# Will this change to a Trainium2 kernel pass its check?

The kernel runs 4 model parts in a row (eva02, gmlpl, whispd, pythia410) on the 8 cores of one Trainium2 chip. It is written with Tile and Bass and kept as a source tree under src/, which a build step joins into one file. The check builds it, runs it in the instruction-level simulator with the race detector on, and compares the outputs with a reference. The source before the change passes.

## The change

~~~diff
--- a/src/common/consts.py
+++ b/src/common/consts.py
@@ -20,7 +20,7 @@
         gp.memset(self.minus[:], -1.0)
         gp.memset(self.half[:], -0.5)
     def warm(self, kit):
-        kit.nc.scalar.activation(kit.small.tile([1, 1], FP32, name="warm")[:], self.ones[0:1, 0:1], ACT.Ln)
+        kit.nc.scalar.activation(kit.small.tile([1, 1], FP32, name="warm")[:], self.ones[0:1, 0:1], ACT.Exp)
     def load(self, kit, dma):
         eye = np.eye(P, dtype=np.float32)
         turn = np.zeros((P, P), np.float32)
--- a/src/eva02/attend.py
+++ b/src/eva02/attend.py
@@ -1,73 +1,55 @@
-from src.common import softmax
 from src.common.arena import Banks, Ring
-from src.common.dims import ACT, ALU, FP32
+from src.common.dims import ACT, ALU, AX, BF16, FP32
 from src.common.interleave import Work
+from src.common.matmul import copy_out
 from src.eva02.config import HD, KT, N
 def run(kit, part):
-    nc, x = kit.nc, part.name
-    first, turns, width, st, ob = part.banks
-    scores, turned, outs = Banks(kit.arena, first, turns, width), Banks(kit.arena, st[0], len(st)), Banks(kit.arena, ob[0], len(ob))
-    pts = Ring(kit.arena, f"eva02.pt.{x}", 2)
-    for p0, n, tiles in part.groups:
-        diag = kit.arena.fresh(f"eva02.diag.{x}")
-        yield from maxima(kit, part, scores, width, diag, tiles)
-        out = outs.take([128, 2, n], FP32, "mix")
-        before = None
-        for heads in ((0,), (1,)) if part.apart else ((0, 1),):
-            for kt in range(KT):
-                ps = turned.take([128, len(heads), n], FP32, "scoreT")
-                transposed(kit, ps, diag, tiles, heads, kt)
-                pt = pts.take()
-                nc.scalar.activation(pt[:, : len(heads), :n], ps[:], ACT.Exp, scale=0.125)
-                if before:
-                    weighted(kit, out, *before, n)
-                before = (pt, heads, kt)
-                yield Work(0.45 * len(heads))
-        weighted(kit, out, *before, n)
-        ln, inv = kit.buf(f"eva02.ln.{x}"), kit.buf(f"eva02.inv.{x}")
-        nc.scalar.activation(ln[:, :n], out[:, 1, :], ACT.Ln)
-        nc.scalar.activation(inv[:, :n], ln[:, :n], ACT.Exp, scale=-1.0)
-        mixT = kit.buf(f"eva02.mixT.{x}")
-        nc.vector.tensor_tensor(out=mixT[:, p0 : p0 + n], in0=out[:, 0, :], in1=inv[:, :n], op=ALU.mult)
-        yield Work(0.5)
+    x = part.name
+    scores, turned, outs = (Banks(kit.arena, *b) for b in part.banks)
+    rings = {n: Ring(kit.arena, f"eva02.{n}.{x}", 2) for n in ("p", "pT")}
+    units = [(t0, rows, h) for t0, rows in part.tiles for h in range(2)]
+    peak, soft, flat, out = {}, {}, {}, {}
+    for u in range(len(units) + 2):
+        if u < len(units):
+            peak[u] = maximum(kit, scores, *units[u])
+        if u >= 1 and u - 1 < len(units):
+            soft[u - 1] = weights(kit, rings["p"], *peak.pop(u - 1), units[u - 1][1])
+        if u >= 1 and u - 1 < len(units):
+            flat[u - 1] = turn(kit, turned, rings["pT"], soft.pop(u - 1), units[u - 1][1], "act" if part.shared and u % 2 else "dve")
+        if u >= 2:
+            t0, rows, h = units[u - 2]
+            out[t0] = out.get(t0) or outs.take([128, rows], FP32, "mix")
+            weighted(kit, out[t0], flat.pop(u - 2), rows, h)
+            if h == 1:
+                at = part.place(t0)
+                copy_out(kit, "act", kit.buf(f"eva02.mixT.{x}")[:, at : at + rows], out.pop(t0)[:])
+        yield Work(1.2)
     at = 0
     for _, own, row in part.pieces:
-        kit.wires.scatter(kit.buf(f"eva02.mixall.{x}")[:, :, row : row + own], mixT[:, at : at + 8 * own], "R p (S j) -> S p R j", j=own)
+        mixT = kit.buf(f"eva02.mixT.{x}")[:, at : at + 8 * own]
+        kit.wires.scatter(kit.buf(f"eva02.mixall.{x}")[:, :, row : row + own], mixT, "R p (S j) -> S p R j", j=own)
         at += 8 * own
-def maxima(kit, part, banks, width, diag, tiles):
-    order = [(ti, h) for h in range(2) for ti in range(len(tiles))] if part.apart else [(ti, h) for ti in range(len(tiles)) for h in range(2)]
-    late = None
-    for ti, h in order:
-        t0, rows = tiles[ti]
-        mx = maximum(kit, banks, width, t0, rows, h)
-        if late:
-            softmax.diagonal(kit, *late)
-        late = (diag[:rows, ti, h, :rows], mx, rows)
-        yield Work(0.5)
-    softmax.diagonal(kit, *late)
-def maximum(kit, banks, width, t0, rows, h):
-    head = slice(HD * h, HD * h + HD)
-    lhsT, kT = kit.buf("eva02.qz")[head, h, t0 : t0 + rows], kit.buf("eva02.kT")
-    parts = []
-    for k0, n in ((0, N),) if width > 1 else ((0, 320), (320, 320)):
-        ps = banks.take([rows, 512 * width], FP32, "score")
-        for a in range(0, n, 512):
-            b = min(n, a + 512)
-            kit.nc.tensor.matmul(ps[:, a:b], lhsT, kT[head, k0 + a : k0 + b], start=True, stop=True)
-        parts.append(ps[:, :n])
-    return softmax.row_maxima(kit, parts, rows)
-def transposed(kit, ps, diag, tiles, heads, kt):
-    nc, at, hs = kit.nc, 0, slice(heads[0], heads[-1] + 1)
-    for ti, (t0, rows) in enumerate(tiles):
-        here = ps[:, :, at : at + rows]
-        qz = kit.buf("eva02.qz")[:, hs, t0 : t0 + rows]
-        nc.tensor.matmul(here, kit.buf("eva02.kT")[:, 128 * kt : 128 * kt + 128], qz, start=at == 0, stop=False, skip_group_check=True)
-        nc.tensor.matmul(here, kit.consts.minus[:rows, :], diag[:rows, ti, hs, :rows], start=False, stop=True, skip_group_check=True)
-        at += rows
-def weighted(kit, out, pt, heads, kt, n):
-    nc, v = kit.nc, kit.buf("eva02.v")
-    for i, h in enumerate(heads):
-        at = slice(HD * h, HD * h + HD)
-        nc.tensor.matmul(out[at, 0, :], v[:, kt, at], pt[:, i, :n], start=kt == 0, stop=kt == KT - 1, skip_group_check=True)
-        nc.tensor.matmul(out[at, 1, :], kit.consts.ones[:, :HD], pt[:, i, :n], start=False, stop=kt == KT - 1, skip_group_check=True)
+def maximum(kit, banks, t0, rows, h):
+    head, kT = slice(HD * h, HD * h + HD), kit.buf("eva02.kT")
+    ps, mx = banks.take([rows, 1024], FP32, "score"), kit.small.tile([128, 1], FP32, name="row_max")
+    for a, b in ((0, 512), (512, N)):
+        kit.nc.tensor.matmul(ps[:, a:b], kit.buf("eva02.qT")[head, t0 : t0 + rows], kT[head, a:b], start=True, stop=True)
+    kit.nc.vector.tensor_reduce(out=mx[:rows], in_=ps[:, :N], axis=AX.X, op=ALU.max, negate=True)
+    return ps, mx
+def weights(kit, ring, ps, mx, rows):
+    nc, p, sums = kit.nc, ring.take(), kit.small.tile([128, 2], FP32, name="row_sum")
+    nc.scalar.activation(p[:rows], ps[:, :N], ACT.Exp, bias=mx[:rows], accum_out=sums[:rows, 0:1])
+    nc.vector.reciprocal(sums[:rows, 1:2], sums[:rows, 0:1])
+    nc.vector.tensor_scalar(out=p[:rows], in0=p[:rows], scalar1=sums[:rows, 1:2], scalar2=None, op0=ALU.mult)
+    return p
+def turn(kit, banks, ring, p, rows, engine):
+    ps, pT = banks.take([128, KT, rows], BF16, "pT"), ring.take()
+    for kt in range(KT):
+        kit.nc.tensor.transpose(ps[:, kt, :], p[:rows, 128 * kt : 128 * kt + 128], kit.consts.ident[:rows, :rows])
+    copy_out(kit, engine, pT[:, :, :rows], ps[:])
+    return pT
+def weighted(kit, out, pT, rows, h):
+    at, v = slice(HD * h, HD * h + HD), kit.buf("eva02.v")
+    for kt in range(KT):
+        kit.nc.tensor.matmul(out[at, :], v[:, kt, at], pT[:, kt, :rows], start=kt == 0, stop=kt == KT - 1)
 
--- a/src/eva02/boot.py
+++ b/src/eva02/boot.py
@@ -2,9 +2,6 @@
 from src.common.matmul import chain
 from src.eva02.config import CH, HT, KT, PARTS
 def blanks(kit):
-    qz = kit.buf("eva02.qz")
-    kit.nc.gpsimd.memset(qz[64:, 0, :], 0.0)
-    kit.nc.gpsimd.memset(qz[:64, 1, :], 0.0)
     for part in PARTS:
         for t in range(HT):
             kit.nc.gpsimd.memset(kit.buf(f"eva02.hidall.{part.name}#{t}")[:, :, part.own :], 1.0)
@@ -13,7 +10,7 @@
     for i in range(2):
         for t in range(KT):
             wider = out[:, i, t, :].rearrange("p (h f e) -> p h f e", h=2, e=2)
-            kit.nc.gpsimd.tensor_copy(wider, cs[:, t, i, :].unsqueeze(1).unsqueeze(3).to_broadcast([128, 2, 32, 2]))
+            kit.nc.gpsimd.tensor_copy(wider, cs[:, i, t, :].unsqueeze(1).unsqueeze(3).to_broadcast([128, 2, 32, 2]))
 def angles(kit):
     for i in range(2):
         wide = kit.arena.bank(2 + 2 * i, [128, 1024], FP32, "angle")
--- a/src/eva02/config.py
+++ b/src/eva02/config.py
@@ -12,8 +12,8 @@
     name: str
     own: int
     pieces: tuple
-    groups: tuple
-    apart: bool
+    tiles: tuple
+    shared: bool
     banks: tuple
     @property
     def n(self):
@@ -25,14 +25,7 @@
                 return at + token - t0
             at += 8 * n
         raise ValueError(token)
-PART_B = Part("b", 24, ((128, 24, 0),), ((0, 192, ((128, 96), (224, 96))),), True, (0, 2, 2, (4, 5), (6,)))
-PART_R = Part(
-    "r",
-    56,
-    ((320, 40, 0), (0, 16, 40)),
-    ((0, 256, ((320, 128), (448, 128))), (256, 192, ((576, 64), (0, 128)))),
-    False,
-    (5, 1, 1, (6,), (7,)),
-)
+PART_B = Part("b", 24, ((128, 24, 0),), ((128, 96), (224, 96)), True, ((0, 2, 2), (4, 2, 1), (6, 2, 1)))
+PART_R = Part("r", 56, ((320, 40, 0), (0, 16, 40)), ((320, 128), (448, 128), (576, 64), (0, 128)), False, ((4, 1, 2), (6, 1, 1), (7, 1, 1)))
 PARTS = (PART_B, PART_R)
 
--- a/src/eva02/load.py
+++ b/src/eva02/load.py
@@ -7,7 +7,7 @@
     for i in range(KT):
         load(sp, [f"eva02.x#{i}"], [(kit.buf(f"eva02.x#{i}")[:], ins["eva02_x"][128 * i : 128 * i + 128, :])])
     kit.consts.load(kit, act)
-    load(act, ["eva02.cs"], [(cs[:, :, i, :], ins[f"eva02_{key}"].rearrange("(p t) f -> p t f", t=KT)) for i, key in enumerate(("cos", "sin"))])
+    load(act, ["eva02.cs"], [(cs[:, i], ins[f"eva02_{key}"].rearrange("(p t) f -> p t f", t=KT)) for i, key in enumerate(("cos", "sin"))])
     for key in "kvq":
         load(act, ["eva02.w" + key], [(kit.buf("eva02.w" + key)[:], ins[f"eva02_w_{key}"].rearrange("(p c) n -> p c n", c=CH))])
     load(sp, ["eva02.first.cols"], FIRST.moves(kit))
--- a/src/eva02/plan.py
+++ b/src/eva02/plan.py
@@ -9,7 +9,7 @@
 BLOCKS = [(f"eva02.{n}", f"eva02_{n}", HT, HP, plain) for n in ("b_gate", "b_up")] + [(f"eva02.{n}", f"eva02_{n}", HCH, HP, plain) for n in ("g_hid", "b_hid")]
 def bufs():
     one = [
-        ("cs", (P, KT, 2, 32), BF16, "boot", "e.qkv"),
+        ("cs", (P, 2, KT, 32), BF16, "boot", "e.qkv"),
         ("spread", (P, 2, KT, P), BF16, "boot", "e.qkv"),
         *((f"w{n}", (P, CH, P), BF16, "boot", "e.qkv") for n in "qkv"),
         ("wf", (P, CH, 3, P), BF16, "boot", "e.qkv"),
@@ -18,7 +18,7 @@
         ("sinT", (P, N), BF16, "boot", "e.qkv"),
         ("bqkv", (1, 3, P), BF16, "boot", "e.qkv"),
         ("biases", (1, 3, P), BF16, "boot", "e.qkv"),
-        ("qz", (P, 2, N), BF16, "boot", "e.down"),
+        ("qT", (P, N), BF16, "e.qkv", "e.down"),
         ("kT", (P, N), BF16, "e.qkv", "e.down"),
         ("v", (P, KT, P), BF16, "e.qkv", "e.down"),
         ("wo", (P, CORES, D), BF16, "e.attend", "g.in"),
@@ -37,20 +37,17 @@
     for part in PARTS:
         x, own, n, last = part.name, part.own, part.n, LAST[part.name]
         attend = ("e.attend", "e.attend" if x == "b" else "e.down")
-        wide = max(g for _, g, _ in part.groups)
         mine = [
             ("xo", (own, D), BF16, "boot", "e.qkv"),
             ("xb", (own, D), FP32, "boot", last),
-            ("diag", (P, 2, 2, P), BF16, *attend),
-            ("ln", (P, wide), FP32, *attend),
-            ("inv", (P, wide), FP32, *attend),
             ("mixT", (P, n), BF16, "e.attend", "e.mix" if x == "b" else "g.in"),
             ("n2", (own, D), BF16, "e.mix", last),
             ("h2T", (P, CH, own), BF16, "e.mix", last),
             ("y", (own, D), BF16, "e.down", "w.mlp"),
         ]
         out += [Buf(f"eva02.{a}.{x}", *rest) for a, *rest in mine]
-        out += ring_bufs(f"eva02.pt.{x}", 2, (P, 2, wide), BF16, *attend)
+        out += ring_bufs(f"eva02.p.{x}", 2, (P, N), BF16, *attend)
+        out += ring_bufs(f"eva02.pT.{x}", 2, (P, KT, P), BF16, *attend)
         out += ring_bufs(f"eva02.sg.{x}", 2, (HP, n), BF16, "e.mlp", last)
         out += ring_bufs(f"eva02.hid.{x}", HT, (HP, n), BF16, "e.mlp", last)
         out += ring_bufs(f"eva02.hg.{x}", HT, (HP, CORES, own), BF16, "e.down", last)
--- a/src/eva02/qkv.py
+++ b/src/eva02/qkv.py
@@ -3,7 +3,7 @@
 from src.common.interleave import Work
 from src.common.matmul import chain, copy_out
 from src.eva02 import boot, norm
-from src.eva02.config import CH, HD, KT
+from src.eva02.config import CH, KT
 def run(kit):
     ns, banks, vbank = Ring(kit.arena, "eva02.n", 2), Banks(kit.arena, 0, 2), Banks(kit.arena, 6, 2)
     mv, ps = {}, {}
@@ -13,12 +13,12 @@
     def turn(i):
         ps[i] = norm.turn(kit, i, mv[i], ns, banks)
     stats(0, 2, 1)
-    boot.spread(kit)
-    boot.angles(kit)
     turn(0)
     stats(3, 4)
+    boot.spread(kit)
     turn(1)
     norm.leave(kit, 0, ps[0], "dve")
+    boot.angles(kit)
     boot.angles_out(kit)
     boot.fold(kit, "kv")
     turn(2)
@@ -64,11 +64,8 @@
     chain(kit, ps[:], [(kit.consts.ident[:], a[:, :n]), (kit.consts.turn[:], b[:, :n])])
     if name == "k":
         copy_out(kit, "act", kit.buf("eva02.kT")[:, at], ps[:])
-        return
-    qz = kit.buf("eva02.qz")
-    for h in range(2):
-        rows = slice(HD * h, HD * h + HD)
-        copy_out(kit, "act", qz[rows, h, at], ps[rows, :])
+    else:
+        nc.scalar.mul(kit.buf("eva02.qT")[:, at], ps[:], 0.125)
 def values(kit, banks, kt):
     wf, hT = kit.buf("eva02.wf"), kit.buf("eva02.hT")
     ps = banks.take([128, 128], FP32, "v")
--- a/src/schedule.py
+++ b/src/schedule.py
@@ -92,8 +92,8 @@
     vectors(kit)
     BLOCKS.turn(kit, 7)
     kit.stream.pump("eva02.wdown#5")
-    rest = {"r.attend": e_attend.run(kit, pr), "r.mix": e_mix.run(kit, pr, 5, 7, 1)}
-    rest |= {"r.mlp": e_mlp.run(kit, pr, Banks(kit.arena, 5, 3), 6.0), "r.down": e_down.run(kit, pr, 5, 7, 4.0)}
+    rest = {"r.attend": e_attend.run(kit, pr), "r.mix": e_mix.run(kit, pr, 4, 6, 2)}
+    rest |= {"r.mlp": e_mlp.run(kit, pr, Banks(kit.arena, 4, 4), 6.0), "r.down": e_down.run(kit, pr, 4, 6, 4.0)}
     fill.add("rest", *(marked(*item) for item in rest.items()))
     fill.chain(e_attend.run(kit, pb))
     enter(kit, "e.mix")
@@ -114,9 +114,9 @@
     enter(kit, "g.in")
     g_plan.COLS.widen(kit)
     kit.stream.pump("gmlpl.wu")
-    fill.chain(g_inproj.gather(kit, gb, Banks(kit.arena, 3, 2)))
+    fill.chain(g_inproj.gather(kit, gb, Banks(kit.arena, 2, 2)))
     fill.chain(g_inproj.side_half(kit, gb, Banks(kit.arena, 0, 2), g_config.SOURCES[:2]))
-    fill.chain(g_inproj.gate_half(kit, gb, Banks(kit.arena, 2, 3)))
+    fill.chain(g_inproj.gate_half(kit, gb, Banks(kit.arena, 2, 2)))
     fill.reach("r.mix")
     enter(kit, "g.gate")
     kit.stream.pump("whispd.wcv")
@@ -126,7 +126,7 @@
     g_prep.picks(kit)
     w_plan.COLS.widen(kit)
     kit.stream.pump("whispd.wcq")
-    fill.chain(g_out.run(kit, g_config.ODD, 3, 3.5))
+    fill.chain(g_out.run(kit, g_config.ODD, 0, 3.5))
     kit.wires.gather(kit.buf("whispd.x")[:].rearrange("p (r f) -> p r f", f=g_config.SLICE), kit.buf("gmlpl.sum.odd")[:], "R p f -> S p R f")
     fill.finish("rest")
     enter(kit, "w.self")
--- a/src/whispd/common.py
+++ b/src/whispd/common.py
@@ -10,7 +10,7 @@
     n, hT = kit.buf("whispd.n"), kit.buf("whispd.hT")
     mv = norm.row_stats(kit, x, N, D, EPS)
     norm.apply(kit, n[:], x, mv, N)
-    norm.feature_major(kit, Banks(kit.arena, 3, 2), n[:], N, CH, lambda c: hT[:, c, :], kit.vecs["whispd.g_" + name], kit.vecs["whispd.b_" + name])
+    norm.feature_major(kit, Banks(kit.arena, 2, 2), n[:], N, CH, lambda c: hT[:, c, :], kit.vecs["whispd.g_" + name], kit.vecs["whispd.b_" + name])
     return hT
 def slot(kit, i):
     return slice(HD, 2 * HD) if i else bass.ds((kit.pid & 1) * (2 * HD), HD)
--- a/src/whispd/cross_attn.py
+++ b/src/whispd/cross_attn.py
@@ -9,7 +9,7 @@
     qT, kT, cv, diag, pT, mixT = (kit.buf("whispd." + n) for n in ("qT", "ckT", "cv", "diag", "pT", "mixT"))
     x1 = kit.buf("whispd.x1")
     hT = common.normed(kit, x1[:], "c")
-    common.heads_of(kit, 4, hT, "cq", qT, "act")
+    common.heads_of(kit, 3, hT, "cq", qT, "act")
     for slot in range(2):
         rows = slice(HD * slot, HD * slot + HD)
         ps = kit.arena.bank(0, [N, MEM], FP32, "score")
@@ -17,7 +17,7 @@
             nc.tensor.matmul(ps[:, k0 : k0 + 512], qT[rows, :], kT[rows, k0 : k0 + 512], start=True, stop=True)
         softmax.max_diag(kit, diag[:, slot, :], ps[:], N)
     out, sums = kit.arena.bank(0, [P, N], FP32, "mix"), kit.arena.bank(1, [P, N], FP32, "sums")
-    banks = Banks(kit.arena, 2, 3)
+    banks = Banks(kit.arena, 2, 2)
     for slot in range(2):
         rows = slice(HD * slot, HD * slot + HD)
         for g in range(0, KT, 4):
--- a/src/whispd/mlp.py
+++ b/src/whispd/mlp.py
@@ -11,10 +11,10 @@
     wup, wdown = kit.buf("whispd.wup"), kit.buf("whispd.wdown")
     hT = common.normed(kit, x2[:], "m")
     for t in range(HT):
-        ps = kit.arena.bank(t, [P, N], FP32, "up")
+        ps = kit.arena.bank(t % 2, [P, N], FP32, "up")
         chain(kit, ps[:], ((wup[:, c, 128 * t : 128 * t + 128], hT[:, c, :]) for c in range(CH)))
         nc.scalar.activation(hid[:, t, :], ps[:], ACT.Gelu_apprx_tanh, bias=kit.vecs["whispd.b_up"][:, t : t + 1])
-    ps = kit.arena.bank(3, [N, 1024], FP32, "down")
+    ps = kit.arena.bank(2, [N, 1024], FP32, "down")
     for t in range(HT):
         for at in common.COLS:
             nc.tensor.matmul(ps[:, at], hid[:, t, :], wdown[:, t, at], start=t == 0, stop=t == HT - 1)
--- a/src/whispd/self_attn.py
+++ b/src/whispd/self_attn.py
@@ -17,7 +17,7 @@
     ident = kit.consts.ident[:N, :N]
     for slot in range(2):
         rows = slice(HD * slot, HD * slot + HD)
-        ps = kit.arena.bank(3 + slot, [N, N], FP32, "score")
+        ps = kit.arena.bank(2 + slot, [N, N], FP32, "score")
         chain(kit, ps[:], [(qT[rows, :], kT[rows, :]), (ident, kit.buf("whispd.mask")[:])])
         softmax.max_diag(kit, diag[:, slot, :], ps[:], N)
     for slot in range(2):
@@ -26,7 +26,7 @@
         shift = (kit.consts.minus[:N, :N], diag[:, slot, :])
         chain(kit, ps[:], [(kT[rows, :], qT[rows, :]), (ident, kit.buf("whispd.maskT")[:]), shift])
         nc.scalar.activation(pT[:N, slot, 0, :], ps[:], ACT.Exp, scale=0.125)
-    out, sums = kit.arena.bank(3, [P, N], FP32, "mix"), kit.arena.bank(4, [P, N], FP32, "sums")
+    out, sums = kit.arena.bank(2, [P, N], FP32, "mix"), kit.arena.bank(3, [P, N], FP32, "sums")
     for slot in range(2):
         rows = slice(HD * slot, HD * slot + HD)
         nc.tensor.matmul(out[rows, :], v[:, rows], pT[:N, slot, 0, :], start=True, stop=True)
@@ -37,7 +37,7 @@
     common.projected(kit, 0, kit.buf("whispd.mixall"), kit.buf("whispd.wo"), kit.buf("whispd.wo2"), kit.vecs["whispd.b_o"], x[:], kit.buf("whispd.x1")[:])
     yield Work(3.0)
 def values(kit, hT):
-    ps, w = kit.arena.bank(2, [N, P], FP32, "v"), kit.buf("whispd.wv")
+    ps, w = kit.arena.bank(3, [N, P], FP32, "v"), kit.buf("whispd.wv")
     for i in range(2):
         at = common.slot(kit, i)
         chain(kit, ps[:, HD * i : HD * i + HD], [*((hT[:, c, :], w[:, c, at]) for c in range(CH)), (HEAD_ROWS.ones(kit, N), kit.vecs["whispd.b_v"][:, at])])
~~~

## Review

The diff moves eva02 part r from banks 5-7 to banks 4-7 and shifts gmlpl and whispd tiles down to banks 0-3 in src/schedule.py and src/whispd. Which chains run beside the "rest" chain, with which bank numbers, and where is "rest" finished, in src/schedule.py around the three hunks?

~~~text
$ cat -n src/schedule.py | sed -n '66,145p'
66	    kit.nc.gpsimd.memset(kit.buf("vec.rows")[:], 0.0)
67	    kit.stream.now(kit.nc.sync, ["vec.rows"], BLOCKS.moves(kit))
68	    e_load.owned(kit)
69	    for load in (e_load.stream, g_load.stream, w_load.stream, p_load.stream):
70	        load(kit)
71	def vectors(kit):
72	    sp, load = kit.nc.sync, kit.stream.now
73	    load(sp, ["rows"], [*e_plan.ROWS.moves(kit), *g_plan.ROWS.moves(kit), *w_plan.HEAD_ROWS.moves(kit), *w_plan.ROWS.moves(kit), *p_plan.ROWS.moves(kit)])
74	    load(sp, ["gmlpl.cols"], g_plan.COLS.moves(kit))
75	    load(sp, ["whispd.cols"], w_plan.COLS.moves(kit))
76	    load(sp, ["pythia410.cols"], p_plan.COLS.moves(kit))
77	    load(sp, ["pythia410.angle"], p_load.angles(kit))
78	def layers(kit, y0, y1):
79	    fill, pb, pr = kit.fill, e_config.PART_B, e_config.PART_R
80	    gb, gc = g_config.PART_B, g_config.PART_C
81	    kit.ropes = Ring(kit.arena, "eva02.rope", 4)
82	    enter(kit, "e.qkv")
83	    fill.chain(e_qkv.run(kit))
84	    e_boot.blanks(kit)
85	    e_plan.COLS.widen(kit)
86	    e_boot.residuals(kit)
87	    fill.add("q", e_qkv.rest_of_q(kit))
88	    fill.add("turn", w_prep.turn_memory(kit, 6))
89	    fill.finish("q", "turn")
90	    enter(kit, "e.attend")
91	    kit.stream.pump("eva02.wup")
92	    vectors(kit)
93	    BLOCKS.turn(kit, 7)
94	    kit.stream.pump("eva02.wdown#5")
95	    rest = {"r.attend": e_attend.run(kit, pr), "r.mix": e_mix.run(kit, pr, 5, 7, 1)}
96	    rest |= {"r.mlp": e_mlp.run(kit, pr, Banks(kit.arena, 5, 3), 6.0), "r.down": e_down.run(kit, pr, 5, 7, 4.0)}
97	    fill.add("rest", *(marked(*item) for item in rest.items()))
98	    fill.chain(e_attend.run(kit, pb))
99	    enter(kit, "e.mix")
100	    fill.chain(e_mix.run(kit, pb, 0, 2, 2))
101	    enter(kit, "e.mlp")
102	    kit.stream.pump("gmlpl.wpos")
103	    g_prep.lower(kit)
104	    fill.add("terms", e_terms.run(kit, 6, 7))
105	    fill.chain(e_mlp.run(kit, pb, Banks(kit.arena, 0, 4), 4.0))
106	    fill.add("spatial", g_prep.turn(kit, Banks(kit.arena, 6, 2)), g_prep.terms(kit, Banks(kit.arena, 6, 2)))
107	    fill.finish("terms")
108	    enter(kit, "e.down")
109	    fill.chain(e_down.run(kit, pb, 0, 2, 3.0))
110	    kit.wires.gather(y0[:, 0:24, :], kit.buf("eva02.y.b")[:], "R p f -> S R p f")
111	    fill.add("mask", w_prep.causal(kit, 6))
112	    fill.finish("spatial")
113	    fill.reach("r.attend")
114	    enter(kit, "g.in")
115	    g_plan.COLS.widen(kit)
116	    kit.stream.pump("gmlpl.wu")
117	    fill.chain(g_inproj.gather(kit, gb, Banks(kit.arena, 3, 2)))
118	    fill.chain(g_inproj.side_half(kit, gb, Banks(kit.arena, 0, 2), g_config.SOURCES[:2]))
119	    fill.chain(g_inproj.gate_half(kit, gb, Banks(kit.arena, 2, 3)))
120	    fill.reach("r.mix")
121	    enter(kit, "g.gate")
122	    kit.stream.pump("whispd.wcv")
123	    fill.chain(g_gate.run(kit, gb, 0, 0.5, True))
124	    fill.reach("r.mlp")
125	    enter(kit, "g.out")
126	    g_prep.picks(kit)
127	    w_plan.COLS.widen(kit)
128	    kit.stream.pump("whispd.wcq")
129	    fill.chain(g_out.run(kit, g_config.ODD, 3, 3.5))
130	    kit.wires.gather(kit.buf("whispd.x")[:].rearrange("p (r f) -> p r f", f=g_config.SLICE), kit.buf("gmlpl.sum.odd")[:], "R p f -> S p R f")
131	    fill.finish("rest")
132	    enter(kit, "w.self")
133	    w_prep.compact(kit)
134	    fill.add("source", w_prep.source(kit, 6))
135	    kit.stream.pump("whispd.wdown")
136	    kit.consts.turned_rows(kit)
137	    fill.finish("mask")
138	    kit.wires.gather(y0[:, 24:80, :], kit.buf("eva02.y.r")[:], "R p f -> S R p f")
139	    fill.chain(w_self.run(kit))
140	    fill.finish("source")
141	    rest = g_inproj.gather(kit, gc, Banks(kit.arena, 6, 2)), g_inproj.side_half(kit, gc, Banks(kit.arena, 6, 2), g_config.SOURCES[2:])
142	    fill.add("gmlp", *rest, g_inproj.gate_half(kit, gc, Banks(kit.arena, 6, 2)), g_gate.run(kit, gc, 6, 3.0, False), *(g_out.run(kit, o, 6, 4.0) for o in g_config.OTHERS))
143	    results.split_rows(kit, kit.outs[0], y0, [(row, 0, 8, j0, n) for part, base in ((pb, 0), (pr, 24)) for row, n, j in part.pieces for j0 in [base + j]])
144	    enter(kit, "w.cross")
145	    fill.chain(w_cross.run(kit))
~~~

Line 97 adds part r's work as "rest", and line 98 chains part b's attention, so banks 4-7 of both parts may interleave; line 131 finishes "rest". How do Banks, bank and fresh in src/common/arena.py, imported by the attend.py hunk, place tiles and order a reuse of a bank or a buffer?

~~~text
$ cat -n src/common/arena.py | sed -n '1,80p'
1	from contextlib import contextmanager
2	from dataclasses import dataclass
3	from concourse import bass
4	from src.common.dims import BANK, bytes_of
5	@dataclass(frozen=True)
6	class Buf:
7	    name: str
8	    shape: tuple
9	    dtype: object
10	    first: str
11	    last: str
12	def place(bufs, stages, limit):
13	    at = {s: i for i, s in enumerate(stages)}
14	    items = []
15	    for b in bufs:
16	        lo, hi = at[b.first], at[b.last]
17	        assert lo <= hi, b
18	        items.append((b.name, bytes_of(b.shape, b.dtype), lo, hi))
19	    assert len({n for n, *_ in items}) == len(items), "two buffers of one name"
20	    keys = (
21	        lambda i: (-i[1] * (1 + i[3] - i[2]), i[0]),
22	        lambda i: (-i[1], i[2], i[0]),
23	        lambda i: (i[2], -i[3], -i[1], i[0]),
24	        lambda i: (-(i[3] - i[2]), -i[1], i[0]),
25	    )
26	    worst = []
27	    for key in keys:
28	        order = sorted(items, key=key)
29	        for _ in range(40):
30	            out, top, late = lowest(order)
31	            if top <= limit:
32	                return out
33	            worst.append((top, late))
34	            order.remove(late)
35	            order.insert(0, late)
36	    raise AssertionError(f"SBUF plan: {min(worst)} for {limit}")
37	def lowest(order):
38	    put, out, top, late = [], {}, 0, None
39	    for item in order:
40	        name, size, lo, hi = item
41	        here = 0
42	        for o, e in sorted((o, o + s) for o, s, l, h in put if l <= hi and lo <= h):
43	            if here + size <= o:
44	                break
45	            here = max(here, e)
46	        put.append((here, size, lo, hi))
47	        out[name] = here
48	        if here + size > top:
49	            top, late = here + size, item
50	    return out, top, late
51	class Arena:
52	    def __init__(self, sbuf, psum, bufs, stages, limit):
53	        self.sbuf, self.psum = sbuf, psum
54	        self.bufs = {b.name: b for b in bufs}
55	        self.offsets = place(bufs, stages, limit)
56	        self.tiles = {}
57	        self.count = 0
58	        self.at = {s: i for i, s in enumerate(stages)}
59	        self.now = stages[0]
60	    def get(self, name):
61	        if name not in self.tiles:
62	            self.tiles[name] = self.fresh(name)
63	        self.check(name)
64	        return self.tiles[name]
65	    def check(self, name):
66	        b = self.bufs[name]
67	        assert self.at[b.first] <= self.at[self.now] <= self.at[b.last], f"{name} lives from {b.first} to {b.last}, not in {self.now}"
68	    def fresh(self, name):
69	        b = self.bufs[name]
70	        self.check(name)
71	        self.count += 1
72	        return self.sbuf.tile(list(b.shape), b.dtype, name=f"{name.replace('.', '_')}_{self.count}", offset=self.offsets[name])
73	    def bank(self, bank, shape, dtype, name):
74	        self.count += 1
75	        return self.psum.tile(list(shape), dtype, name=f"ps_{name}_{self.count}", offset=bank * BANK)
76	class Banks:
77	    def __init__(self, arena, first, turns, width=1):
78	        self.arena, self.first, self.turns, self.width, self.n = arena, first, turns, width, 0
79	    def take(self, shape, dtype, name):
80	        b = self.first + (self.n % self.turns) * self.width
~~~

Arena lines 68-75 pass a fixed offset to sbuf.tile and psum.tile; the shown lines set no wait themselves, so the library decides what a new tile over live bytes does. Where does lib/concourse handle an offset in tile allocation, release and overlap?

~~~text
$ grep -rnE 'offset.*(overlap|release|None = None)|overlap|def (tile|release|_release|alloc)\b|release_tile|auto_release' lib/concourse/tile.py
(library or docs, not printed)
~~~

The search pointed to lib/concourse/tile.py lines 596, 1581 and 2147; line 1581 defines tile. What does tile in those lines do with an offset?

~~~text
$ cat -n lib/concourse/tile.py | sed -n '1575,1654p'
(library or docs, not printed)
~~~

Those lines build a single-tile pool without an offset parameter, so they did not show the offset form the arena uses. Which lines under docs state what happens when a tile at a given offset meets a live tile, and when a tile is released?

~~~text
$ grep -rnE 'offset=|given offset|live tile|older tile|stale|same bytes' docs
(library or docs, not printed)
~~~

The search pointed to docs/trainium-docs/programming-models/02-tile.md lines 48-65: overlapping tiles with offsets get waits. The new Banks for part r scores has one turn of two banks, yet attend.py's loop calls maximum(u) before weights(u-1) reads the earlier tile. Is a late reader of the older tile waited for, refused, or left unguarded?

~~~text
$ cat -n docs/trainium-docs/programming-models/02-tile.md | sed -n '24,68p'
(library or docs, not printed)
~~~

Line 48 answers it: a later tile's first write waits for the last use of the earlier one, so a hazard here is a cycle of waits. Open hazards: scores, turned and outs tiles held over a yield while parts b and r share banks 4-7; e_mix and e_down moved to 4 and 6. Which banks does src/eva02/mix.py hold, and over which yields?

~~~text
$ cat -n src/eva02/mix.py | sed -n '1,45p'
1	from src.common import norm, tokens
2	from src.common.arena import Banks
3	from src.common.dims import CORES, FP32
4	from src.common.interleave import Wait, Work
5	from src.eva02.config import CH, D, EPS
6	HALVES = (slice(0, 512), slice(512, D))
7	def run(kit, part, bank, turn_bank, turns):
8	    x, own = part.name, part.own
9	    mixall, wo, x1, n2, h2T = kit.buf(f"eva02.mixall.{x}"), kit.buf("eva02.wo"), *(kit.buf(f"eva02.{n}.{x}") for n in ("xb", "n2", "h2T"))
10	    yield Wait(3.0)
11	    ps = kit.arena.bank(bank, [128, D], FP32, "wo")
12	    tokens.products(kit, ps, own, HALVES, ((mixall[:, r, :], wo[:, r, :], r < 2, r >= CORES - 2) for r in range(CORES)), halves_last=True)
13	    yield Work(2.2)
14	    tokens.added(kit, x1[:], x1[:], ps, own, x1, HALVES)
15	    mv = norm.row_stats(kit, x1[:], own, D, EPS)
16	    norm.apply(kit, n2[:], x1[:], mv, own)
17	    yield Wait(3.0)
18	    norm.feature_major(kit, Banks(kit.arena, turn_bank, turns), n2[:], own, CH, lambda c: h2T[:, c, :], kit.vecs["eva02.g_m"], kit.vecs["eva02.b_m"])
19	    for i in range(2):
20	        kit.wires.gather(kit.buf(f"eva02.h2all{i}.{x}")[:], h2T[:, 4 * i : 4 * i + 4, :], "R p c j -> S p R c j")
21	    yield Work(0.6)
~~~

The yields let one chain run inside another: Work is imported from src.common.interleave in attend.py. How does src/common/interleave.py advance a background chain such as "rest"?

~~~text
$ grep -rnE . src/common/interleave.py
1:from dataclasses import dataclass, field
2:class Work(float):
3:    pass
4:class Wait(float):
5:    pass
6:class Mark(str):
7:    pass
8:def marked(name, steps):
9:    yield from steps
10:    yield Mark(name)
11:@dataclass
12:class Filler:
13:    name: str
14:    steps: object
15:    ready: float = 0.0
16:@dataclass
17:class Fillers:
18:    now: float = 0.0
19:    queue: list = field(default_factory=list)
20:    open: object = None
21:    marks: set = field(default_factory=set)
22:    def add(self, name, *stages):
23:        self.queue.append(Filler(name, (what for steps in stages for what in steps), self.now))
24:    def step(self):
25:        f = self.open
26:        try:
27:            what = next(f.steps)
28:        except StopIteration:
29:            self.queue.remove(f)
30:            self.open = None
31:            return
32:        if isinstance(what, Mark):
33:            self.marks.add(what)
34:        elif isinstance(what, Wait):
35:            f.ready, self.open = self.now + what, None
36:        else:
37:            self.now += what
38:    def reach(self, mark):
39:        while mark not in self.marks:
40:            if self.open is None:
(65 lines in all)
~~~

mix.py holds a "wo" tile from line 11 over the Work yield of line 13 until line 14, and takes its turn tiles at line 18; the search reached src/common/interleave.py line 40 only. When do chain and fill run a filler's step between the main chain's steps, and in what queue order?

~~~text
$ cat -n src/common/interleave.py | sed -n '38,65p'
38	    def reach(self, mark):
39	        while mark not in self.marks:
40	            if self.open is None:
41	                self.open = next((f for f in self.queue if f.ready <= self.now), None)
42	            if self.open is None:
43	                self.now = min(f.ready for f in self.queue)
44	                continue
45	            self.step()
46	    def spend(self, us):
47	        end = self.now + us
48	        while self.now < end:
49	            if self.open is None:
50	                self.open = next((f for f in self.queue if f.ready <= self.now), None)
51	            if self.open is None:
52	                self.now = min([end, *(f.ready for f in self.queue)])
53	                continue
54	            self.step()
55	    def finish(self, *names):
56	        while left := [f for f in self.queue if f.name in names]:
57	            if self.open is None:
58	                self.open = left[0]
59	            self.step()
60	    def chain(self, steps):
61	        for what in steps:
62	            if isinstance(what, Wait):
63	                self.spend(what)
64	            else:
65	                self.now += what
~~~

Lines 38-65 show that fillers step in a main Wait, reach or finish, not in a main Work, so attend.py for part b, with Work yields, lets no filler in. A filler left open at Work may still hold banks 4-7 while main code goes on. Which arena.bank and Banks calls, with fixed numbers or parameters, do other files make?

~~~text
$ grep -rnE '(Banks\(kit\.arena|arena\.bank\()' src
src/gmlpl/gate.py:25:            ps[m] = kit.arena.bank(bank + m % (M if together else 2), [P, n], FP32, "side")
src/gmlpl/out.py:18:    ps = kit.arena.bank(bank, [out.rows, 1024], FP32, "gout")
src/gmlpl/out.py:28:    ps = kit.arena.bank(bank, [out.rows, SLICE], FP32, "gsum")
src/schedule.py:96:    rest |= {"r.mlp": e_mlp.run(kit, pr, Banks(kit.arena, 5, 3), 6.0), "r.down": e_down.run(kit, pr, 5, 7, 4.0)}
src/schedule.py:105:    fill.chain(e_mlp.run(kit, pb, Banks(kit.arena, 0, 4), 4.0))
src/schedule.py:106:    fill.add("spatial", g_prep.turn(kit, Banks(kit.arena, 6, 2)), g_prep.terms(kit, Banks(kit.arena, 6, 2)))
src/schedule.py:117:    fill.chain(g_inproj.gather(kit, gb, Banks(kit.arena, 3, 2)))
src/schedule.py:118:    fill.chain(g_inproj.side_half(kit, gb, Banks(kit.arena, 0, 2), g_config.SOURCES[:2]))
src/schedule.py:119:    fill.chain(g_inproj.gate_half(kit, gb, Banks(kit.arena, 2, 3)))
src/schedule.py:141:    rest = g_inproj.gather(kit, gc, Banks(kit.arena, 6, 2)), g_inproj.side_half(kit, gc, Banks(kit.arena, 6, 2), g_config.SOURCES[2:])
src/schedule.py:142:    fill.add("gmlp", *rest, g_inproj.gate_half(kit, gc, Banks(kit.arena, 6, 2)), g_gate.run(kit, gc, 6, 3.0, False), *(g_out.run(kit, o, 6, 4.0) for o in g_config.OTHERS))
src/common/arena.py:82:        return self.arena.bank(b, shape, dtype, name)
src/common/vectors.py:65:        ps = kit.arena.bank(bank, [128, self.n], BF16, "vec")
src/whispd/common.py:13:    norm.feature_major(kit, Banks(kit.arena, 3, 2), n[:], N, CH, lambda c: hT[:, c, :], kit.vecs["whispd.g_" + name], kit.vecs["whispd.b_" + name])
src/whispd/common.py:19:    ps = kit.arena.bank(bank, [P, N], FP32, "heads")
src/whispd/common.py:32:    ps = kit.arena.bank(bank, [N, 1024], FP32, "proj")
src/whispd/cross_attn.py:15:        ps = kit.arena.bank(0, [N, MEM], FP32, "score")
src/whispd/cross_attn.py:19:    out, sums = kit.arena.bank(0, [P, N], FP32, "mix"), kit.arena.bank(1, [P, N], FP32, "sums")
src/whispd/cross_attn.py:20:    banks = Banks(kit.arena, 2, 3)
src/whispd/mlp.py:14:        ps = kit.arena.bank(t, [P, N], FP32, "up")
src/whispd/mlp.py:17:    ps = kit.arena.bank(3, [N, 1024], FP32, "down")
src/whispd/mlp.py:25:    ps = kit.arena.bank(0, [N, SLICE], FP32, "sum")
src/whispd/self_attn.py:20:        ps = kit.arena.bank(3 + slot, [N, N], FP32, "score")
src/whispd/self_attn.py:25:        ps = kit.arena.bank(slot, [N, N], FP32, "scoreT")
src/whispd/self_attn.py:29:    out, sums = kit.arena.bank(3, [P, N], FP32, "mix"), kit.arena.bank(4, [P, N], FP32, "sums")
src/whispd/self_attn.py:40:    ps, w = kit.arena.bank(2, [N, P], FP32, "v"), kit.buf("whispd.wv")
src/whispd/prep.py:10:    banks = Banks(kit.arena, first_bank, 2)
src/whispd/prep.py:24:    banks, ring = Banks(kit.arena, first_bank, 2), Ring(kit.arena, "whispd.part", 2)
src/whispd/prep.py:56:    ps = kit.arena.bank(bank, [N, N], BF16, "maskT")
src/pythia410/attend.py:10:        rows, ps = slice(HD * h, HD * h + HD), kit.arena.bank(4 + h, [B, PAST + 1], FP32, "score")
src/pythia410/attend.py:22:    ps = kit.arena.bank(6, [P, 2, B], BF16, "pT")
src/pythia410/attend.py:26:    out = kit.arena.bank(7, [P, B, 2], FP32, "mix")
src/pythia410/qkv.py:13:    banks = Banks(kit.arena, 0, 2)
src/pythia410/qkv.py:19:    ps = kit.arena.bank(2, [B, 3 * P], FP32, "qkv")
src/pythia410/qkv.py:28:    ps = kit.arena.bank(3, [P, 2, B], BF16, "qkT")
src/pythia410/out.py:9:        ps = kit.arena.bank(t % 2, [P, B], FP32, "up")
src/pythia410/out.py:15:    ps = kit.arena.bank(2, [B, D], FP32, "out")
src/pythia410/out.py:25:    ps = kit.arena.bank(4, [B, SLICE], FP32, "sum")
src/pythia410/prep.py:9:    banks = Banks(kit.arena, first_bank, 2)
src/eva02/boot.py:19:        wide = kit.arena.bank(2 + 2 * i, [128, 1024], FP32, "angle")
(50 lines in all)
~~~

The search, on the source before the change, listed main-chain calls that reach bank 4 at lines 117 (banks 3-4) and 119 (banks 2-4) of schedule.py, which the diff narrows to banks 2-3; gate.py line 25 depends on M, gmlpl/out.py line 18 spans 1024 FP32 columns, and down.py is not among the 40 lines shown. Which banks does src/eva02/down.py take from its arguments, and does a tile live over a yield?

~~~text
$ cat -n src/eva02/down.py | sed -n '1,45p'
1	from src.common import norm, tokens
2	from src.common.dims import ALU, CORES, FP32
3	from src.common.interleave import Wait, Work
4	from src.eva02.config import D, EPS, HID, HP, HT
5	HALVES = (slice(0, 512), slice(512, D))
6	def run(kit, part, bank, gram_bank, wait):
7	    nc, x, own = kit.nc, part.name, part.own
8	    w = [kit.buf(f"eva02.wdown#{i}") for i in range(6)]
9	    x1, y = kit.buf(f"eva02.xb.{x}"), kit.buf(f"eva02.y.{x}")
10	    gains = kit.vecs["eva02.g_hid.16"].rearrange("p (r t) -> p r t", t=HT)
11	    yield Wait(wait)
12	    ps, gram = kit.arena.bank(bank, [128, D], FP32, "down"), kit.arena.bank(gram_bank, [own, own + 1], FP32, "gram")
13	    for t in range(HT):
14	        raw, hg = kit.buf(f"eva02.hidall.{x}#{t}"), kit.buf(f"eva02.hg.{x}#{t}")
15	        nc.vector.tensor_tensor(out=hg[:], in0=raw[:, :, :own], in1=gains[:, :, t].unsqueeze(2).to_broadcast([HP, CORES, own]), op=ALU.mult)
16	        for r in range(CORES):
17	            nc.tensor.matmul(gram[:], raw[:, r, :own], raw[:, r, :], start=t == 0 and r == 0, stop=t == HT - 1 and r == CORES - 1)
18	        yield Work(0.5)
19	        if t == HT - 1:
20	            mv = statistics(kit, gram, own)
21	            pre(kit, x1, mv, own)
22	        terms = [(hg[:, r, :], w[(HT * r + t) // 4][:, (HT * r + t) % 4, :], t == 0 and r < 2, t == HT - 1 and r >= CORES - 2) for r in range(CORES)]
23	        for r in range(0, CORES, 4):
24	            if t < HT - 1:
25	                tokens.products(kit, ps, own, HALVES, terms[r : r + 4])
26	                yield Work(1.1)
27	        if t == HT - 1:
28	            for half in HALVES:
29	                tokens.products(kit, ps, own, (half,), terms)
30	                yield Work(1.1)
31	    tokens.scaled(kit, y[:], x1[:], mv[:, 1:2], ps, own, x1, HALVES)
32	def statistics(kit, gram, own):
33	    nc = kit.nc
34	    mv, junk = kit.small.tile([own, 4], FP32, name="hid_mv"), kit.small.tile([own, own], FP32, name="hid_junk")
35	    nc.vector.tensor_tensor_reduce(
36	        out=junk[:], in0=gram[:, :own], in1=kit.consts.ident[:own, :own], scale=1.0, scalar=0.0, op0=ALU.mult, op1=ALU.add, accum_out=mv[:, 1:2]
37	    )
38	    nc.vector.tensor_copy(mv[:, 0:1], gram[:, own : own + 1])
39	    nc.vector.tensor_scalar(out=mv[:, 0:2], in0=mv[:, 0:2], scalar1=1.0 / HID, scalar2=None, op0=ALU.mult)
40	    norm.variance(kit, mv, mv[:, 2:3], own)
41	    norm.rsqrt(kit, mv[:, 1:2], EPS, own)
42	    nc.vector.tensor_scalar(out=mv[:, 2:3], in0=mv[:, 0:1], scalar1=mv[:, 1:2], scalar2=-1.0, op0=ALU.mult, op1=ALU.mult)
43	    return mv
44	def pre(kit, x1, mv, own):
45	    nc, s1, s2 = kit.nc, kit.buf("eva02.s1"), kit.buf("eva02.s2")
~~~

down.py holds bank (two halves up to D) and gram_bank from line 12 over Work yields: 4, 5 and 6 now. Still open: M in gate.py, D and N, surviving users of qz, cs, groups or apart, AX, the meaning of negate, and the size of kit.small. What do these definitions and uses read across src?

~~~text
$ grep -rnE '^(M|D|N|KT|HD|MEM)\b.*=|\bqz\b|eva02\.cs\b|\bAX\b.*=|\.groups|\.apart|negate=|name="small"|small =|kit\.small,|import .*\bM\b|range\(M\)' src
src/gmlpl/config.py:2:N, D, HID = 512, 768, 3072
src/gmlpl/config.py:5:M = 3
src/gmlpl/inproj.py:5:from src.gmlpl.config import CH, CHANNELS, D, EPS, M
src/gmlpl/inproj.py:32:    for m in range(M):
src/gmlpl/gate.py:4:from src.gmlpl.config import EPS, M, SOURCES
src/gmlpl/gate.py:36:            for m in range(M):
src/gmlpl/gate.py:38:        for m in range(M):
src/gmlpl/gate.py:41:        for m in range(M):
src/gmlpl/plan.py:5:from src.gmlpl.config import CH, CHANNELS, D, HID, M, N, ODD, OTHERS, PARTS, SHIFT, SLICE, SOURCES
src/gmlpl/out.py:6:from src.gmlpl.config import D, M, SHIFT, SLICE
src/gmlpl/out.py:21:        for m in range(M):
src/gmlpl/prep.py:5:from src.gmlpl.config import M, N, SHIFT, SOURCES
src/gmlpl/prep.py:34:    for m in range(M):
src/schedule.py:48:        small = stack.enter_context(tc.tile_pool(name="small", bufs=6))
src/common/dims.py:6:AX = mybir.AxisListType
src/whispd/config.py:1:N, D, HEADS, HD = 96, 768, 12, 64
src/whispd/config.py:2:MEM = 1536
src/whispd/config.py:6:KT = MEM // 128
src/eva02/boot.py:5:    qz = kit.buf("eva02.qz")
src/eva02/boot.py:6:    kit.nc.gpsimd.memset(qz[64:, 0, :], 0.0)
src/eva02/boot.py:7:    kit.nc.gpsimd.memset(qz[:64, 1, :], 0.0)
src/eva02/boot.py:12:    cs, out = kit.buf("eva02.cs"), kit.buf("eva02.spread")
src/eva02/config.py:2:N, D, HEADS, HD = 640, 1024, 16, 64
src/eva02/config.py:8:KT = N // 128
src/eva02/plan.py:21:        ("qz", (P, 2, N), BF16, "boot", "e.down"),
src/eva02/plan.py:40:        wide = max(g for _, g, _ in part.groups)
src/eva02/attend.py:11:    for p0, n, tiles in part.groups:
src/eva02/attend.py:16:        for heads in ((0,), (1,)) if part.apart else ((0, 1),):
src/eva02/attend.py:38:    order = [(ti, h) for h in range(2) for ti in range(len(tiles))] if part.apart else [(ti, h) for ti in range(len(tiles)) for h in range(2)]
src/eva02/attend.py:50:    lhsT, kT = kit.buf("eva02.qz")[head, h, t0 : t0 + rows], kit.buf("eva02.kT")
src/eva02/attend.py:63:        qz = kit.buf("eva02.qz")[:, hs, t0 : t0 + rows]
src/eva02/attend.py:64:        nc.tensor.matmul(here, kit.buf("eva02.kT")[:, 128 * kt : 128 * kt + 128], qz, start=at == 0, stop=False, skip_group_check=True)
src/eva02/load.py:6:    cs = kit.buf("eva02.cs")
src/eva02/load.py:10:    load(act, ["eva02.cs"], [(cs[:, :, i, :], ins[f"eva02_{key}"].rearrange("(p t) f -> p t f", t=KT)) for i, key in enumerate(("cos", "sin"))])
src/eva02/qkv.py:68:    qz = kit.buf("eva02.qz")
src/eva02/qkv.py:71:        copy_out(kit, "act", qz[rows, h, at], ps[rows, :])
~~~

M is 3, so gate.py at bank 0 takes banks 0-2; no reader of groups, apart or qz turned up outside the files in the diff, and the pool named small is opened with bufs=6. That search printed no line with negate, and the SBUF plan and the activation accum_out were not worked through. Does the changed kernel pass the check?

## Verdict

1. The change replaces attention through transposed scores by row softmax plus PE transposes, drops qz for a scaled qT, moves part r to banks 4-7, and moves gmlpl and whispd tiles to banks 0-3.
2. Before and now, Tile offsets order bank reuse: a first write waits for the last use of the earlier tile (02-tile.md line 48). One hazard is a cycle of waits.
3. Heaviest risk: part r scores have one turn, banks 4-5, and maximum(u) precedes weights(u-1). The matmul waits for the Exp of u-1, which needs maximum(u-1) and a p slot last read by turn(u-3); both come earlier in program order. No cycle.
4. Parts b and r overlap in banks 4-7, but fillers step in Wait, reach and finish (interleave.py 38-65), and the new attend yields Work, so part b ends first.
5. An open filler may hold 4-6 (mix.py 11-14, down.py 12-31). Main calls then use 0-3: gather and gate_half 2-3, the gate 0-2 with M = 3, out.py line 18 from bank 0. Without the narrowing, bank 4 would be shared. Line 131 finishes "rest" before enter(kit, "w.self") at line 132.
6. The cross score, MEM 1536, spans banks 0-2; cq heads at 3 are clear of it.
7. Open, weighed as small: SBUF placement, where part buffers grow modestly while qT halves qz; accum_out and negate semantics. The factor 0.125 is exact in BF16. Likely a pass.

Forecast: passes.

## The check

~~~text
tile_stack_eva02_gmlpl_whispd_pythia410.py: 50 modules, 1913 lines
Relative error of output 0 in the simulator: 4.868e-03
Relative error of output 1 in the simulator: 6.221e-03
Relative error of output 2 in the simulator: 7.748e-03
Relative error of output 3 in the simulator: 8.255e-03
1 passed
~~~

## What the pass rests on

The check passed on all four outputs, which leaves open what keeps one outs bank of part r, bank 7 in config.py, from blocking. In attend.py, units puts both heads of a tile side by side, so one out tile closes before the next opens. Does the build still order the kernel when units runs all tiles of head 0 first?

The units order puts heads innermost, so part r, with four tiles and one outs bank, finishes each out tile before the next is written. With heads outermost, weighted for the second tile waits for the copy of the first, which needs its head 1, unit 4. The pT slot of unit 4 is freed by weighted of unit 2, which waits for bank 7 too. Those waits close a cycle, so the Tile scheduler should refuse the build as a deadlock.

~~~diff
--- a/src/eva02/attend.py
+++ b/src/eva02/attend.py
@@ -7,7 +7,7 @@
     x = part.name
     scores, turned, outs = (Banks(kit.arena, *b) for b in part.banks)
     rings = {n: Ring(kit.arena, f"eva02.{n}.{x}", 2) for n in ("p", "pT")}
-    units = [(t0, rows, h) for t0, rows in part.tiles for h in range(2)]
+    units = [(t0, rows, h) for h in range(2) for t0, rows in part.tiles]
     peak, soft, flat, out = {}, {}, {}, {}
     for u in range(len(units) + 2):
         if u < len(units):
~~~

Likely a deadlock at the build: Tile's scheduler should report a wait for a tile slot between part r's mix tiles on bank 7, and the 8 cores should never run.

~~~text
tile_stack_eva02_gmlpl_whispd_pythia410.py: 50 modules, 1913 lines
E   concourse.bass_interp.DeadlockException: Deadlock detected!
E   Tile ps_mix_165_944 (needed by I-945, InstMatmult from src/eva02/attend.py:54) is waiting for a slot of tag 'offset=14336 bytes=2048 bufs=1 align_bytes=32' of pool 'banks' (bufs=1); all of that tag's slots are held by ps_mix_159_891.
E   If the tiles on a line above must be live at the same time, raise bufs= for their tag or give some of them another tag.
E   If tiles on the same bytes must be live at the same time, give one of them other bytes, for example with offset= or a larger ring window.
Core 0 deadlocked waiting for tile slot ps_mix_165_944 (space=PSUM, bytes=262144, tag=Some("offset=14336 bytes=2048 bufs=1 align_bytes=32_banks_98")) in I-945
(cores stuck: [0]; every core's waits and its program are in check.log)
1 failed
~~~

## Why

In src/eva02/attend.py, units puts both heads of a tile side by side, so weighted fills a mix tile for both heads and copy_out reads it before the next mix tile is written. Part r's outs have one turn, on bank 7 (src/eva02/config.py); this order passed. With heads outermost, the second mix tile came before head 1 of the first, and Tile's scheduler stopped the build: ps_mix_165_944 waited for the slot at offset 14336, held by ps_mix_159_891. The printed message names only mix tiles, so it does not show whether the pT ring has a part; the runs do not isolate the other bank moves. In these sources, part r's one mix bank held where both heads of one mix tile were finished before the next was written, and failed where the next was needed first.

Read before the verdict: src/schedule.py:66-145, src/common/arena.py:1-80, lib/concourse/tile.py:1575-1654, docs/trainium-docs/programming-models/02-tile.md:24-68, src/eva02/mix.py:1-45, src/common/interleave.py:38-65, src/eva02/down.py:1-45.
